# Will this change to a Trainium2 kernel pass its check?

The kernel runs 3 model parts in a row (sdxl, openelm, qwen317) on the 8 cores of one Trainium2 chip. It is written with Tile and Bass and kept as a source tree under src/, which a build step joins into one file. The check builds it, runs it in the instruction-level simulator with the race detector on, and compares the outputs with a reference. The source before the change passes.

## The change

~~~diff
--- a/src/common/stream.py
+++ b/src/common/stream.py
@@ -6,8 +6,6 @@
 def in_columns(tensor, part, source, n=2):
     width = source.shape[-1] // n
     return [(tensor, part[..., width * i:width * i + width], source[..., width * i:width * i + width]) for i in range(n)]
-def by_row(tensor, part, source):
-    return [(tensor, part[:, :, j], source[:, :, j]) for j in range(source.shape[2])]
 class Stream:
     def __init__(self, k, loads):
         self.k, self.loads, self.i = k, loads, 0
--- a/src/openelm/ffn.py
+++ b/src/openelm/ffn.py
@@ -3,7 +3,7 @@
 from src.common.kernel import Act
 from src.common.matmul import gated, partial_sums
 from src.common.order import section
-from src.common.warm import paced, warm
+from src.common.warm import warm
 from src.openelm.config import KT, ROWS, SENT, TOKENS
 from src.qwen317 import rows as intake
 def up(s, banks):
@@ -36,8 +36,7 @@
     with section(k, "openelm_ffn") as s:
         s.act.eng.preload_act_table(Act.Silu)
         intake.start(s)
-        warm(s, 3, "e_ffn")
-        paced(s, 5, "e_ffn")
+        warm(s, 1, "e_ffn")
         s.dve.did(s.dve.eng.memset(t["e_hid"][64:128, len(ROWS) - 1, :], 0.0))
         banks = Banks(s, "e_ffn")
         ready = up(s, banks)
--- a/src/qwen317/config.py
+++ b/src/qwen317/config.py
@@ -1,5 +1,6 @@
 EPS = 1e-6
 KT = 16
+ORDER = [8 * a + 4 * g + j for a in range(2) for j in range(4) for g in range(2)]
 HALF = 384
 HIDDEN = 6
 
--- a/src/qwen317/ffn.py
+++ b/src/qwen317/ffn.py
@@ -6,18 +6,18 @@
 from src.common.order import section
 from src.common.outputs import store
 from src.common.warm import paced, warm
-from src.qwen317.config import HALF, HIDDEN, KT
+from src.qwen317.config import HALF, HIDDEN, ORDER
 def gains(s):
     t = s.k.t
     src = t["q_hR"][:].rearrange("p r (j q n) -> p j q r n", j=4, q=3)
-    out = []
-    for i in range(16):
+    out = {}
+    for n, i in enumerate(ORDER):
         q, j = i // 4, i % 4
         dst, g = t["q_hT"][:, i, :].rearrange("p (r n) -> p r n", r=8), vec(s.k, "qwen317_g_m", 4 * j + q)
-        if i % 2:
-            out.append((s.act, s.act.did(s.act.eng.activation(dst, src[:, j, q % 3], Act.Copy, scale=g))))
+        if n % 2:
+            out[i] = s.act, s.act.did(s.act.eng.activation(dst, src[:, j, q % 3], Act.Copy, scale=g))
         else:
-            out.append((s.dve, s.dve.did(s.dve.eng.tensor_scalar(out=dst, in0=src[:, j, q % 3], scalar1=g, scalar2=None, op0=Alu.mult))))
+            out[i] = s.dve, s.dve.did(s.dve.eng.tensor_scalar(out=dst, in0=src[:, j, q % 3], scalar1=g, scalar2=None, op0=Alu.mult))
     return out
 def up(s, ready):
     k, t, pe, dve = s.k, s.k.t, s.pe, s.dve
@@ -25,10 +25,10 @@
     banks = t.banks("q_ffn", "gated")
     def products(a):
         cols = slice(HALF * a, HALF * a + HALF)
-        for i in range(KT):
+        for i in ORDER:
             pe.wait(*ready[i])
             for ps, w in zip(banks[2 * a:2 * a + 2], ("q_wg", "q_wu")):
-                inst = pe.eng.matmul(ps[:, 0:HALF], t["q_hT"][:, i, :], t[f"{w}{i // 8}"][:, i % 8, cols], start=i == 0, stop=i == KT - 1)
+                inst = pe.eng.matmul(ps[:, 0:HALF], t["q_hT"][:, i, :], t[f"{w}{4 * (i // 8) + i % 4}"][:, i % 8 // 4, cols], start=i == ORDER[0], stop=i == ORDER[-1])
         counts.append(pe.did(inst))
     def hidden(a):
         cols = slice(HALF * a, HALF * a + HALF)
@@ -71,9 +71,9 @@
         s.seal(s.act, s.dve)
         warm(s, 5, "q_ffn")
         paced(s, 7, "q_ffn")
-        s.touch(t.bank("q_ffn", "spare"), "q_wg0", "q_wu0", "q_wg1")
+        s.touch(t.bank("q_ffn", "spare"), *(f"q_wg{i}" for i in range(8)), "q_wu0", "q_wu1")
         down(s, *up(s, gains(s)))
-        s.finished(s.pe, t["q_hT"], t["q_wg0"], t["q_wg1"], t["q_wu0"], t["q_wu1"], t["q_hn"], t["q_hid"], t["q_wdn0"], t["q_wdn1"], t["ident"])
+        s.finished(s.pe, t["q_hT"], *(t[f"q_w{n}{i}"] for n in "gu" for i in range(8)), t["q_hn"], t["q_hid"], t["q_wdn0"], t["q_wdn1"], t["ident"])
         others = k.pair[0], k.pair[2], k.pair[3]
         s.finished(s.act, t["q_hR"], t["q_hT"], t["vecs1"], t["q_sil"], t["epsc"], *others)
         s.finished(s.dve, t["q_hR"], t["q_hT"], t["vecs1"], t["q_sil"], t["q_hn"], t["q_hid"], *others)
--- a/src/qwen317/intake.py
+++ b/src/qwen317/intake.py
@@ -18,8 +18,7 @@
         v, m = rms_turn(s, ps, n, t["ste"], t.bank("q_intake", "small"), t.bank("q_intake", "turned"), EPS, "q_intake")
         out = t["q_hS"][:].rearrange("p (j q) n -> p j q n", j=4)
         dve.wait(pe, m)
-        for j in range(4):
-            n = dve.did(dve.eng.tensor_copy(out[:, j], v[:, j, 0:96].rearrange("p (q n) -> p q n", q=3)[:, :, 0:16]))
+        n = dve.did(dve.eng.tensor_copy(out, v[:, :, 0:96].rearrange("p j (q n) -> p j q n", q=3)[:, :, :, 0:16]))
         s.ready(dve, n, t["q_hS"])
         s.ready(s.act, ffn.total(s), t["y1"])
         dve.wait(pe)
--- a/src/qwen317/loads.py
+++ b/src/qwen317/loads.py
@@ -1,12 +1,12 @@
-from src.common.stream import by_row, in_columns, runs
+from src.common.stream import in_columns, runs
 def loads(k):
     t, ins = k.t, k.ins
     out = {}
-    for i in range(2):
-        for n in ("gate", "up"):
-            w, dst = runs(ins["qwen317_w_" + n], 4, 4), t[f"q_w{n[0]}{i}"]
-            for j, load in enumerate(by_row(dst, dst[:].rearrange("p (g j) n -> p g j n", j=4), w[:, 2 * i:2 * i + 2])):
-                out[f"q_{n}{4 * i + j}"] = [load]
+    for n in ("gate", "up"):
+        w = runs(ins["qwen317_w_" + n], 4, 4)
+        for i in range(8):
+            dst = t[f"q_w{n[0]}{i}"]
+            out[f"q_{n}{i}"] = [(dst, dst[:], w[:, 2 * (i // 4):2 * (i // 4) + 2, i % 4])]
     w = ins["qwen317_w_down"].rearrange("(a p b) n -> a p b n", a=2, b=3)
     for a in range(2):
         for i, load in enumerate(in_columns(t[f"q_wdn{a}"], t[f"q_wdn{a}"][:], w[a])):
--- a/src/qwen317/plan.py
+++ b/src/qwen317/plan.py
@@ -5,8 +5,8 @@
     "q_sum": [("sums", (2, 3), ()), ("spare", (4,), ())],
 }
 REGIONS = [
-    *((f"q_wg{i}", 12288 * i, [128, 8, 768], BF16, "s_rs", "q_ffn") for i in range(2)),
-    *((f"q_wu{i}", 24576 + 12288 * i, [128, 8, 768], BF16, "e_ag", "q_ffn") for i in range(2)),
+    *((f"q_wg{i}", 3072 * i, [128, 2, 768], BF16, "s_rs", "q_ffn") for i in range(8)),
+    *((f"q_wu{i}", 24576 + 3072 * i, [128, 2, 768], BF16, "e_ag", "q_ffn") for i in range(8)),
     *((f"q_wdn{a}", 105472 + 12288 * a, [128, 3, 2048], BF16, "e_rs", "q_ffn") for a in range(2)),
     ("pickQ", 211136, [128, 64], F32, "s_ffn", "q_sum"),
     ("q_hR", 147456, [128, 8, 192], BF16, "q_ag", "q_ffn"),
--- a/src/schedule.py
+++ b/src/schedule.py
@@ -32,12 +32,12 @@
             send_next()
             with section(k, "sums") as s:
                 consts.make_sums(s)
-        stream.go("gate0", sent=["opS0a", "opS0b", "opS0c", "opS1a", "opS1b", "ckvS"])
+        stream.go("gate0", "gate1", sent=["opS0a", "opS0b", "opS0c", "opS1a", "opS1b", "ckvS"])
         cross_kv.halves(k)
         with cross.exchange(k) as exchange:
             rows.first(k)
             exchange.rows()
-            stream.go("gate1", "up0", got=["h2Ra", "h2Rb"], behind=True)
+            stream.go("up0", got=["h2Ra", "h2Rb"], behind=True)
             cross.run(k)
             exchange.sums()
             stream.go("up1", sent=["coS0", "coS1"], got=["coR0", "coR1"])
@@ -47,19 +47,19 @@
             stream.go("down0", "down1", "e_qkv", "e_wo0", "e_wo1", "e_gate", sent=["h3Sa"])
             ffn.run(k)
             exchange.hidden_sums()
-            stream.go("e_wo2", "e_up", sent=["rsS0", "rsS1", "rsS2", "rsS3a", "rsS3b"])
+            stream.go("e_wo2", *q("gate", 0, 1), sent=["rsS0", "rsS1", "rsS2", "rsS3a", "rsS3b"])
             hand_over.run(k)
             exchange.keys()
-            stream.go("e_down", *q("gate", 0, 2), sent=["e_kvS"])
+            stream.go("e_up", "e_down", *q("gate", 1, 2), sent=["e_kvS"])
             e_attn.run(k)
             exchange.next_gather()
         with e_ffn.exchange(k):
-            stream.go(*q("gate", 2, 8), *q("up", 0, 2), sent=["e_hSa", "e_hSb"])
+            stream.go(*q("gate", 2, 8), *q("up", 0, 1), sent=["e_hSa", "e_hSb"])
             e_ffn.run(k)
-        stream.go(*q("up", 2, 6), sent=["e_rsS0", "e_rsS1a", "e_rsS1b"])
+        stream.go(*q("up", 1, 3), sent=["e_rsS0", "e_rsS1a", "e_rsS1b"])
         q_intake.run(k)
         q_ffn.gather(k)
-        stream.go(*q("up", 6, 8), *q("down", 0, 4), behind=True)
+        stream.go(*q("up", 3, 8), *q("down", 0, 4), behind=True)
         q_intake.store_out(k)
         q_ffn.run(k)
         q_ffn.exchange(k)
--- a/src/sdxl/attn.py
+++ b/src/sdxl/attn.py
@@ -106,14 +106,17 @@
         put = source.take()
         warm(s, 3, "attn", "idle", cut=2)
         heads.turn(8)
+        s.pe.wait(s.act, max(put, heads.exp[9]))
+        heads.project(0, (0,), (2,))
+        heads.project(1, (0,), (0, 1))
         heads.mix(1)
         heads.turn(9)
-        s.pe.wait(s.act, max(put, heads.exp[9]))
-        heads.project(0, (0,), (2,))
+        heads.project(0, (1,))
         heads.mix(2)
-        heads.project(0, (1,))
+        heads.project(1, (1,), (0, 1))
         heads.project(0, (2,))
-        heads.project(1, (0, 1, 2))
+        heads.project(1, (2,), (0, 1))
+        heads.project(1, (0, 1, 2), (2, 3))
         warm(s, 2, "attn", "idle", cut=2)
         s.finished(s.pe, "qT", "kTo", "kTr", "qT2", "kTo2", "kTr2", "vo", "vr", "P", "PT", "ident", "mixS", "s_wo", "memT", "s_wckv")
         s.seal(s.act, s.dve)
~~~

## Review

The diff splits q_wg and q_wu into eight tiles each, reorders loads in src/schedule.py and moves matmuls in src/sdxl/attn.py. This look, from the hunk on src/qwen317/ffn.py, asks what stands before the matmuls there and what touch, seal and finished are given.

~~~text
$ cat -n src/qwen317/ffn.py | sed -n '1,80p'
1	from src.common.arena import BF16
2	from src.common.consts import vec
3	from src.common.exchange import ALL, all_gather, issue, to_owners, to_rank_zero
4	from src.common.kernel import Act, Alu
5	from src.common.matmul import accumulate, gated
6	from src.common.order import section
7	from src.common.outputs import store
8	from src.common.warm import paced, warm
9	from src.qwen317.config import HALF, HIDDEN, KT
10	def gains(s):
11	    t = s.k.t
12	    src = t["q_hR"][:].rearrange("p r (j q n) -> p j q r n", j=4, q=3)
13	    out = []
14	    for i in range(16):
15	        q, j = i // 4, i % 4
16	        dst, g = t["q_hT"][:, i, :].rearrange("p (r n) -> p r n", r=8), vec(s.k, "qwen317_g_m", 4 * j + q)
17	        if i % 2:
18	            out.append((s.act, s.act.did(s.act.eng.activation(dst, src[:, j, q % 3], Act.Copy, scale=g))))
19	        else:
20	            out.append((s.dve, s.dve.did(s.dve.eng.tensor_scalar(out=dst, in0=src[:, j, q % 3], scalar1=g, scalar2=None, op0=Alu.mult))))
21	    return out
22	def up(s, ready):
23	    k, t, pe, dve = s.k, s.k.t, s.pe, s.dve
24	    counts, done = [], {}
25	    banks = t.banks("q_ffn", "gated")
26	    def products(a):
27	        cols = slice(HALF * a, HALF * a + HALF)
28	        for i in range(KT):
29	            pe.wait(*ready[i])
30	            for ps, w in zip(banks[2 * a:2 * a + 2], ("q_wg", "q_wu")):
31	                inst = pe.eng.matmul(ps[:, 0:HALF], t["q_hT"][:, i, :], t[f"{w}{i // 8}"][:, i % 8, cols], start=i == 0, stop=i == KT - 1)
32	        counts.append(pe.did(inst))
33	    def hidden(a):
34	        cols = slice(HALF * a, HALF * a + HALF)
35	        gate, up_ = ((None, ps[:, 0:HALF], counts[a]) for ps in banks[2 * a:2 * a + 2])
36	        n = gated(s, None, gate, up_, t["q_sil"][:, a, :], 0, t["q_hn"][:, cols], Act.Silu)
37	        pe.wait(dve, n)
38	        if a:
39	            s.ready(dve, n, k.pair[1])
40	        ps = t.bank("q_ffn", "turned", a).bitcast(BF16)[:, 0:HALF].rearrange("p (b n) -> p b n", b=3)
41	        for b in range(3):
42	            inst = pe.eng.transpose(ps[:, b, :], t["q_hn"][:, HALF * a + b:HALF * a + HALF:3], t["ident"][:, :])
43	        n = dve.take(pe, pe.did(inst), t["q_hid"][:, 3 * a:3 * a + 3, :], ps)
44	        done.update({3 * a + b: (dve, n) for b in range(3)})
45	    products(0)
46	    products(1)
47	    s.touch(t.bank("q_ffn", "spare"), "q_wdn0")
48	    hidden(0)
49	    return done, lambda: hidden(1)
50	def down(s, ready, second):
51	    t, half = s.k.t, HIDDEN // 2
52	    banks = [t.bank("q_ffn", "down", n) for n in range(4)]
53	    part = lambda n, steps, **ends: accumulate(s, banks[n], lambda i: t["q_hid"][:, i, :], lambda i: t[f"q_wdn{i // half}"][:, i % half, 512 * n:512 * n + 512],
54	                                               steps, ready=ready, **ends)
55	    part(0, range(half), last=False)
56	    second()
57	    for n in range(1, 4):
58	        part(n, range(half), last=False)
59	    for n in range(4):
60	        lane, out = (s.dve, s.act)[n % 2], t[f"q_rsS{n}"]
61	        s.ready(lane, lane.take(s.pe, part(n, range(half, HIDDEN), first=False), out[:], banks[n]), out)
62	def gather(k):
63	    t = k.t
64	    all_gather(k, [(t["q_hR"][:], t["q_hS"][:].rearrange("p a n -> p (a n)"))], 4, output=(t["y1R"], t["y1"]))
65	def run(k):
66	    t = k.t
67	    with section(k, "qwen_ffn") as s:
68	        s.act.eng.preload_act_table(Act.Silu)
69	        s.early(s.act, t["q_hT"][:, 1, 0:1], t["q_sil"][:, 0, 0:1])
70	        s.early(s.dve, t["q_hT"][:, 0, 0:1], t["q_hn"][:, 0:1])
71	        s.seal(s.act, s.dve)
72	        warm(s, 5, "q_ffn")
73	        paced(s, 7, "q_ffn")
74	        s.touch(t.bank("q_ffn", "spare"), "q_wg0", "q_wu0", "q_wg1")
75	        down(s, *up(s, gains(s)))
76	        s.finished(s.pe, t["q_hT"], t["q_wg0"], t["q_wg1"], t["q_wu0"], t["q_wu1"], t["q_hn"], t["q_hid"], t["q_wdn0"], t["q_wdn1"], t["ident"])
77	        others = k.pair[0], k.pair[2], k.pair[3]
78	        s.finished(s.act, t["q_hR"], t["q_hT"], t["vecs1"], t["q_sil"], t["epsc"], *others)
79	        s.finished(s.dve, t["q_hR"], t["q_hT"], t["vecs1"], t["q_sil"], t["q_hn"], t["q_hid"], *others)
80	def exchange(k):
~~~

The lines show s.early on s.act at q_hT[:, 1, 0:1] (line 69), while the new ORDER 0, 4, 1, 5 gives slice 1 to s.dve in gains. From line 69 this look follows the import of section: what do early, seal, touch, ready and finished do in src/common/order.py?

~~~text
$ cat -n src/common/order.py | sed -n '1,80p'
1	from contextlib import contextmanager
2	from concourse import mybir
3	class Lane:
4	    def __init__(self, name, eng, sem):
5	        self.name, self.eng, self.sem = name, eng, sem
6	        self.start()
7	    def start(self):
8	        self.n, self.seen = 0, {}
9	    def did(self, inst):
10	        inst.then_inc(self.sem, 1)
11	        self.n += 1
12	        return self.n
13	    def wait(self, lane, n=None):
14	        n = lane.n if n is None else n
15	        if self.seen.get(lane.name, 0) < n:
16	            self.eng.wait_ge(lane.sem, n)
17	            self.seen[lane.name] = n
18	    def copy(self, out, src, scale=None):
19	        if self.name == "act":
20	            return self.did(self.eng.copy(out, src) if scale is None else self.eng.activation(out, src, mybir.ActivationFunctionType.Copy, scale=scale))
21	        if scale is None:
22	            return self.did(self.eng.tensor_copy(out, src))
23	        return self.did(self.eng.tensor_scalar(out=out, in0=src, scalar1=scale, scalar2=None, op0=mybir.AluOpType.mult))
24	    def take(self, pe, n, out, src, scale=None):
25	        self.wait(pe, n)
26	        return self.copy(out, src, scale)
27	class Section:
28	    def __init__(self, k, done):
29	        self.k, self.done, self.last, self.sealed = k, done, [], []
30	        self.pe, self.act, self.dve, self.pool = (k.lanes[n] for n in ("pe", "act", "dve", "pool"))
31	        for lane in k.lanes.values():
32	            lane.start()
33	    def ready(self, lane, n, *tensors):
34	        self.done.setdefault((lane.sem, n), []).extend(t[:] for t in tensors)
35	    def finished(self, lane, *tensors):
36	        self.last.append((lane, [self.k.t[t] if isinstance(t, str) else t for t in tensors]))
37	    def early(self, lane, *parts):
38	        for part in parts:
39	            if lane.name == "act":
40	                lane.did(lane.eng.copy(part, self.k.t["epsc"][0:part.shape[0], 0:1]))
41	            else:
42	                lane.did(lane.eng.memset(part, 0.0))
43	        lane.wait(lane)
44	    def touch(self, bank, *tensors):
45	        for t in tensors:
46	            col = self.k.t[t][:, 0, 0:1]
47	            self.pe.eng.matmul(bank[0:1, 0:1], col, col, start=True, stop=True)
48	    def seal(self, *lanes):
49	        self.sealed += lanes
50	    def close(self):
51	        for lane in self.sealed:
52	            mark = self.k.t["seal_" + lane.name]
53	            lane.did(lane.eng.copy(mark[:], self.k.t["epsc"][0:1, 0:1]) if lane.name == "act" else lane.eng.memset(mark[:], 0.0))
54	            self.finished(lane, mark)
55	        for lane, tensors in self.last:
56	            self.ready(lane, lane.n, *tensors)
57	@contextmanager
58	def section(k, name):
59	    done = {}
60	    with k.tc.tile_critical(name=name, done=done):
61	        s = Section(k, done)
62	        yield s
63	        s.close()
~~~

order.py lines 37-43 show that early is a real write on its lane followed by a wait of that lane on itself; no cross-lane wait. Hazards opened: (a) s.act early write and s.dve gain write of q_hT slice 1; (b) weight bytes shared with a live tile; (c) queue order in src/schedule.py; (d) PSUM groups, P reads in src/sdxl/attn.py. Following tile_critical at line 60: how does the library place waits and order accesses inside it?

~~~text
$ grep -rnE 'tile_critical|class .*[Rr]ace|def .*race|vector_clock|happens.before' lib/concourse
(library or docs, not printed)
~~~

For hazards (b) and (c), from the hunks on src/schedule.py: in what order do the streams, sections and exchanges stand, and which sent and got tiles gate each load?

~~~text
$ cat -n src/schedule.py | sed -n '1,80p'
1	from src.common import consts, setup
2	from src.common.order import section
3	from src.common.stream import Stream
4	from src.openelm import attn as e_attn, ffn as e_ffn, hand_over, loads as e_loads, plan as e_plan, tables
5	from src.qwen317 import ffn as q_ffn, intake as q_intake, loads as q_loads, plan as q_plan
6	from src.sdxl import attn, cross, cross_kv, ffn, loads as s_loads, plan as s_plan, qkv, rows
7	STEPS = ["setup", "s_self", "s_ckv", "s_mix", "s_oproj", "s_cq", "s_rows", "s_ag", "s_ffn", "s_rs", "e_in", "e_kv", "e_attn", "e_ag", "e_ffn", "e_rs",
8	         "q_in", "q_ag", "q_ffn", "q_rs", "q_sum", "end"]
9	def plan(k):
10	    for table in (consts.REGIONS, s_plan.REGIONS, e_plan.REGIONS, q_plan.REGIONS):
11	        k.t.place_all(table)
12	    for table in (s_plan.BANKS, e_plan.BANKS, q_plan.BANKS):
13	        k.t.plan_banks(table)
14	    return Stream(k, s_loads.loads(k) | e_loads.loads(k) | q_loads.loads(k))
15	def q(what, a, b):
16	    return [f"q_{what}{i}" for i in range(a, b)]
17	def run(k):
18	    stream = plan(k)
19	    with k.tc.manual_schedule():
20	        setup.load_first(k)
21	        stream.go("x", "qkv")
22	        with section(k, "constants") as s:
23	            consts.make(s)
24	        stream.go("ckv", "wo")
25	        setup.load_rows(k)
26	        stream.go("wcq", "wco")
27	        qkv.run(k)
28	        qkv.exchange(k)
29	        with attn.exchange(k) as send_next:
30	            setup.load(k)
31	            attn.run(k)
32	            send_next()
33	            with section(k, "sums") as s:
34	                consts.make_sums(s)
35	        stream.go("gate0", sent=["opS0a", "opS0b", "opS0c", "opS1a", "opS1b", "ckvS"])
36	        cross_kv.halves(k)
37	        with cross.exchange(k) as exchange:
38	            rows.first(k)
39	            exchange.rows()
40	            stream.go("gate1", "up0", got=["h2Ra", "h2Rb"], behind=True)
41	            cross.run(k)
42	            exchange.sums()
43	            stream.go("up1", sent=["coS0", "coS1"], got=["coR0", "coR1"])
44	            rows.last(k)
45	            exchange.gather()
46	            setup.burst(k, "small_tables", k.pool, tables.small_loads(k))
47	            stream.go("down0", "down1", "e_qkv", "e_wo0", "e_wo1", "e_gate", sent=["h3Sa"])
48	            ffn.run(k)
49	            exchange.hidden_sums()
50	            stream.go("e_wo2", "e_up", sent=["rsS0", "rsS1", "rsS2", "rsS3a", "rsS3b"])
51	            hand_over.run(k)
52	            exchange.keys()
53	            stream.go("e_down", *q("gate", 0, 2), sent=["e_kvS"])
54	            e_attn.run(k)
55	            exchange.next_gather()
56	        with e_ffn.exchange(k):
57	            stream.go(*q("gate", 2, 8), *q("up", 0, 2), sent=["e_hSa", "e_hSb"])
58	            e_ffn.run(k)
59	        stream.go(*q("up", 2, 6), sent=["e_rsS0", "e_rsS1a", "e_rsS1b"])
60	        q_intake.run(k)
61	        q_ffn.gather(k)
62	        stream.go(*q("up", 6, 8), *q("down", 0, 4), behind=True)
63	        q_intake.store_out(k)
64	        q_ffn.run(k)
65	        q_ffn.exchange(k)
66	        q_ffn.store_out(k)
~~~

The schedule puts q_up0 in the e_ffn stream, q_up1 and q_up2 next, q_up3 to q_up7 last; the grep pointed to lib/concourse/tile_rust.pyi lines 673 and 849 for tile_critical. This look asks whether entering a tile_critical body orders its lanes among themselves or makes each wait for its inputs.

~~~text
$ cat -n lib/concourse/tile_rust.pyi | sed -n '845,905p'
(library or docs, not printed)
~~~

The schedule look left open who shares the q_wg and q_wu bytes. From the REGIONS hunk on src/qwen317/plan.py: which regions are placed in the arena, at which offsets and for which steps?

~~~text
$ grep -rnE '\[128, .*(BF16|F32), "|^ +\(+f?"[a-zA-Z_0-9{}]+", .*\[' src
src/sdxl/plan.py:14:    ("s_wq", 0, [128, 10, 320], BF16, "setup", "s_self"),
src/sdxl/plan.py:15:    ("s_wk", 6400, [128, 10, 320], BF16, "setup", "s_self"),
src/sdxl/plan.py:16:    ("s_wv", 12800, [128, 10, 320], BF16, "setup", "s_self"),
src/sdxl/plan.py:17:    ("s_wckv", 19200, [128, 2, 16, 160], BF16, "setup", "s_self"),
src/sdxl/plan.py:18:    ("s_wo", 29440, [128, 3, 1280], BF16, "setup", "s_self"),
src/sdxl/plan.py:19:    *((f"opS0{c}", 47360 + 1024 * i, [128, n], BF16, "s_self", "s_mix") for i, (c, n) in enumerate(zip("abc", (512, 512, 256)))),
src/sdxl/plan.py:20:    *((f"opS1{c}", 49920 + 1280 * i, [128, 640], BF16, "s_self", "s_mix") for i, c in enumerate("ab")),
src/sdxl/plan.py:21:    ("s_wcq", 60160, [128, 10, 640], BF16, "setup", "s_rows"),
src/sdxl/plan.py:22:    ("s_wco", 72960, [128, 5, 1280], BF16, "setup", "s_rows"),
src/sdxl/plan.py:23:    ("s_wg", 0, [128, 10, 640], BF16, "s_mix", "s_ffn"),
src/sdxl/plan.py:24:    ("s_wu", 12800, [128, 10, 640], BF16, "s_mix", "s_ffn"),
src/sdxl/plan.py:25:    ("s_wdn", 111360, [128, 5, 1280], BF16, "s_mix", "s_ffn"),
src/sdxl/plan.py:26:    ("stl", 105088, [128, 20], F32, "s_rows", "s_rows"),
src/sdxl/plan.py:27:    ("resid", 133376, [128, 640], F32, "s_oproj", "end"),
src/sdxl/plan.py:28:    ("rows7", 135936, [128, 640], BF16, "setup", "e_in"),
src/sdxl/plan.py:29:    ("norm4", 25600, [128, 4, 640], BF16, "s_rows", "s_rows"),
src/sdxl/plan.py:30:    ("xg", 105472, [128, 640], F32, "s_rows", "s_rows"),
src/sdxl/plan.py:31:    *((f"opR{m}", 37120 + 2560 * m, [128, 1280], BF16, "s_self", "s_oproj") for m in range(2)),
src/sdxl/plan.py:32:    ("ckvR", 141312, [128, 8, 320], BF16, "s_self", "s_mix"),
src/sdxl/plan.py:33:    *((f"h3R{c}", a, [128, 8, 128 * n], BF16, "s_oproj", "s_ffn") for c, a, n in (("a", 146432, 1), ("b", 148480, 2), ("c", 152576, 2))),
src/sdxl/plan.py:34:    ("rsRa", 156672, [128, 3840], BF16, "s_oproj", "e_in"),
src/sdxl/plan.py:35:    ("rsRb", 164352, [128, 1280], BF16, "s_oproj", "e_in"),
src/sdxl/plan.py:36:    ("y0R", 166912, [128, 8, 640], BF16, "s_oproj", "end"),
src/sdxl/plan.py:37:    *((f"x{j}", 156672 + 2560 * j, [128, 1280], BF16, "setup", "s_self") for j in range(2)),
src/sdxl/plan.py:38:    *((f"xn{j}", 161792 + 2560 * j, [128, 1280], BF16, "s_self", "s_self") for j in range(2)),
src/sdxl/plan.py:39:    ("st1", 132608, [128, 64], F32, "s_self", "s_self"),
src/sdxl/plan.py:40:    ("st2", 132864, [128, 30], F32, "s_self", "s_self"),
src/sdxl/plan.py:41:    ("hT", 177152, [128, 10, 256], BF16, "s_self", "s_self"),
src/sdxl/plan.py:42:    *((name, a, [128, 2, 256], BF16, "s_self", "s_self") for name, a in (("qT", 187392), ("kTo", 188928), ("kTr", 190464))),
src/sdxl/plan.py:44:    ("vo", 192000, [128, 2, 320], BF16, "s_self", "s_self"),
src/sdxl/plan.py:45:    ("vr", 193280, [128, 2, 320], BF16, "s_self", "s_self"),
src/sdxl/plan.py:46:    ("P", 194560, [128, 4, 512], BF16, "s_self", "s_self"),
src/sdxl/plan.py:47:    ("PT", 198656, [128, 3, 4, 256], BF16, "s_self", "s_self"),
src/sdxl/plan.py:48:    ("mixS", 52480, [128, 3, 256], BF16, "setup", "s_self"),
src/sdxl/plan.py:49:    ("xr", 204800, [128, 640], BF16, "setup", "s_oproj"),
src/sdxl/plan.py:50:    ("mem", 111360, [128, 2048], BF16, "setup", "s_self"),
src/sdxl/plan.py:51:    ("memT", 115456, [128, 16, 128], BF16, "s_self", "s_self"),
src/sdxl/plan.py:52:    ("ckvS", 138752, [128, 320], BF16, "s_self", "s_mix"),
src/sdxl/plan.py:53:    ("ckT", 92160 + 1280, [128, 5, 128], BF16, "s_rows", "s_rows"),
src/sdxl/plan.py:54:    ("c_xn", 94720, [128, 640], BF16, "s_rows", "s_rows"),
(131 lines in all)
~~~

Lines 845 to 905 of tile_rust.pyi showed only the signature of tile_critical, so ordering inside it stays open. The region grep stopped at src/sdxl/plan.py: s_wg and s_wu sit from 0 to 25600, live to s_ffn. Next from the import of plan in src/schedule.py: which openelm regions share 0 to 49152 while q_wg (from s_rs) or q_wu (from e_ag) live?

~~~text
$ cat -n src/openelm/plan.py | sed -n '1,70p'
1	from src.common.arena import F32, BF16
2	BANKS = {
3	    "e_in": [("picked", (0,), ()), ("small", (1,), ()), ("turned", (2,), ()), ("spare", (3,), ()), ("products", (4, 5), ()), ("sums", (6, 7), ()),
4	             ("kv_turned", (1,), ("small",)), ("q_turned", (2,), ("turned",))],
5	    "e_attn": [("scores", (0, 1, 2), ()), ("spare", (5,), ()), ("turned", (3, 4, 5), ("spare",)), ("values", (6,), ()), ("sums", (7,), ()),
6	               ("mixed", (6, 0, 3), ("values", "scores", "turned")), ("small", (1,), ("scores",)), ("rows_turned", (2,), ("scores",))],
7	    "e_ffn": [("picked", (7,), ()), ("spare", (6,), ()), ("ring", tuple(range(7)), ("spare",))],
8	}
9	REGIONS = [
10	    ("e_wq", 25600, [128, 12, 768], BF16, "s_ag", "e_in"),
11	    ("e_wkv", 44032, [128, 2, 12, 192], BF16, "s_ag", "e_in"),
12	    ("e_wo", 53248, [128, 6, 1536], BF16, "s_ag", "e_attn"),
13	    ("e_wg", 71680, [128, 12, 448], BF16, "s_ag", "e_ffn"),
14	    ("e_wu", 82432, [128, 12, 448], BF16, "s_rs", "e_ffn"),
15	    ("e_wdn", 93184, [128, 4, 1536], BF16, "s_ag", "e_ffn"),
16	    ("e_tab", 207360, [96, 2, 5, 64], F32, "s_ffn", "e_in"),
17	    ("e_mask", 209920, [128, 256], BF16, "s_ffn", "e_attn"),
18	    ("e_cs", 210688, [96, 2, 32], BF16, "s_ag", "s_ffn"),
19	    ("e_g", 210816, [96, 2, 64], BF16, "s_ag", "s_ffn"),
20	    ("e_iq", 211072, [128, 1], F32, "s_ag", "s_ffn"),
21	    ("e_ik", 206080, [128, 256], BF16, "s_ffn", "s_ffn"),
22	    ("kvR", 125952, [128, 8, 3, 32], BF16, "s_oproj", "e_attn"),
23	    ("e_hRa", 127488, [128, 8, 128], BF16, "s_oproj", "e_ffn"),
24	    ("e_hRb", 141312, [128, 8, 256], BF16, "s_oproj", "e_ffn"),
25	    ("e_rsRa", 156672, [128, 1536], BF16, "e_rs", "q_in"),
26	    ("e_rsRb", 159744, [128, 1536], BF16, "e_rs", "q_in"),
27	    ("y1R", 61440, [128, 8, 384], BF16, "e_ffn", "end"),
28	    ("ste", 132352, [128, 32], F32, "e_in", "q_in"),
29	    ("rows_bf", 177152, [128, 512], BF16, "e_in", "q_in"),
30	    ("squares", 193536, [128, 512], BF16, "e_in", "q_in"),
31	    ("diag", 211392, [128, 128], BF16, "e_in", "q_in"),
32	    ("e_hT", 178176, [128, 12, 32], BF16, "e_in", "e_in"),
33	    ("e_q5", 179200, [96, 5, 64], F32, "e_in", "e_in"),
34	    ("e_qr", 186880, [96, 5, 64], F32, "e_in", "e_in"),
35	    ("e_tmp", 180480, [96, 2, 5, 64], F32, "e_in", "e_in"),
36	    ("e_rot", 183040, [96, 6, 64], BF16, "e_in", "e_in"),
37	    ("e_kvS", 183808, [128, 96], BF16, "e_in", "e_kv"),
38	    ("e_qT", 184064, [64, 3, 128], BF16, "e_in", "e_attn"),
39	    ("e_v", 184832, [128, 3, 2, 64], BF16, "e_attn", "e_attn"),
40	    ("e_P", 185600, [128, 3, 256], BF16, "e_attn", "e_attn"),
41	    ("e_sq", 185600, [96, 5, 64], F32, "e_in", "e_in"),
42	    ("e_PT", 187392, [128, 3, 2, 128], BF16, "e_attn", "e_attn"),
43	    ("e_mT", 188928, [128, 6, 32], BF16, "e_attn", "e_attn"),
44	    ("e_hSa", 189440, [128, 4, 32], BF16, "e_attn", "e_ag"),
45	    ("e_hSb", 189696, [128, 8, 32], BF16, "e_attn", "e_ag"),
46	    ("e_hid", 190208, [128, 4, 256], BF16, "e_ffn", "e_ffn"),
47	    ("e_sil", 192512, [128, 2, 256], BF16, "e_ffn", "e_ffn"),
48	    ("e_rsS0", 194560, [128, 1536], BF16, "e_ffn", "e_rs"),
49	    *((f"e_rsS1{c}", 197632 + 1536 * i, [128, 768], BF16, "e_ffn", "e_rs") for i, c in enumerate("ab")),
50	    ("y1", 200704, [128, 384], BF16, "q_in", "end"),
51	]
~~~

For hazard (d), from the hunk on src/sdxl/attn.py: which bank and accumulation group does heads.project write, and which mixS slices does each moved call need?

~~~text
$ cat -n src/sdxl/attn.py | sed -n '45,124p'
45	            lane, cols = (s.act, s.dve)[j], slice(128 * j, 128 * j + 128)
46	            n = lane.take(s.pe, self.turned[u], t["PT"][:, 2, :, cols], pt[:, :, cols])
47	            if j:
48	                self.put[hd] = lane, n
49	            else:
50	                s.pe.wait(lane, n)
51	        elif j:
52	            lane = s.dve if hd % 2 else s.act
53	            if hd >= 2:
54	                lane.wait(s.pe, self.mixed)
55	            self.put[hd] = lane, lane.take(s.pe, self.turned[u], t["PT"][:, hd % 2], pt)
56	    def mix(self, i):
57	        s, t, m = self.s, self.s.k.t, SLOTS[i]
58	        heads = range(2 * i, 2 * i + m // 64)
59	        for hd in heads:
60	            s.pe.wait(*self.put[hd])
61	        if i:
62	            s.pe.wait(s.act, self.mixes[i - 1])
63	        mp = t.bank("attn", "mixed", i)[:, 0:256]
64	        for kt in range(4):
65	            v = (t["vo"], t["vr"])[kt // 2][:, kt % 2, :]
66	            for hd in heads:
67	                p = 64 * (hd % 2)
68	                inst = s.pe.eng.matmul(mp[p:p + 64, :], v[:, 64 * hd:64 * hd + 64], t["PT"][:, (0, 1, 0, 1, 2)[hd], kt, :], start=kt == 0, stop=kt == 3)
69	        self.mixed = s.pe.did(inst)
70	        order = lambda ap, axes: ap.rearrange(f"p ({axes}) -> p r m t", r=8, m=2)
71	        self.mixes[i] = s.act.take(s.pe, self.mixed, order(t["mixS"][0:m, i, :], "m r t"), order(mp[0:m, :], "r m t"))
72	    def project(self, m, slots, only=range(4)):
73	        s, t = self.s, self.s.k.t
74	        for n, (ps, (name, at, a, width)) in enumerate(zip(t.banks("attn", f"out{m}"), CHUNKS[m])):
75	            if n not in only:
76	                continue
77	            for i in slots:
78	                s.pe.wait(s.act, self.mixes[i])
79	                inst = s.pe.eng.matmul(ps[:, 0:width], t["mixS"][:, i, 128 * m:128 * m + 128], t["s_wo"][:, i, a:a + width], start=i == 0, stop=i == 2)
80	            if slots[-1] == 2:
81	                lane = (s.dve, s.act)[(n + m) % 2]
82	                s.ready(lane, lane.take(s.pe, s.pe.did(inst), t[name][:, at:at + width], ps[:, 0:width]), t[name])
83	def run(k):
84	    t = k.t
85	    with section(k, "attn") as s:
86	        s.early(s.act, t["st2"][:, 1:2], t["P"][:, 0, 0:1])
87	        s.early(s.dve, t["st2"][:, 0:1])
88	        make_pairs(s)
89	        heads, source = Heads(s), cross_kv.Products(s)
90	        heads.scores(0)
91	        heads.scores(1)
92	        warm(s, 7, "attn", cut=4)
93	        heads.normalize(0)
94	        for u in range(2, 10):
95	            heads.scores(u)
96	            if u < 4:
97	                warm(s, 1 + u % 2, "attn")
98	            source.go((0, 0, 0, 3, 3, 3, 2, 3, 2, 0)[u])
99	            if u > 7:
100	                heads.project(0, (0,), (u - 8,))
101	            heads.normalize(u - 1)
102	            heads.turn(u - 2)
103	            if u == 6:
104	                heads.mix(0)
105	        heads.normalize(9)
106	        put = source.take()
107	        warm(s, 3, "attn", "idle", cut=2)
108	        heads.turn(8)
109	        heads.mix(1)
110	        heads.turn(9)
111	        s.pe.wait(s.act, max(put, heads.exp[9]))
112	        heads.project(0, (0,), (2,))
113	        heads.mix(2)
114	        heads.project(0, (1,))
115	        heads.project(0, (2,))
116	        heads.project(1, (0, 1, 2))
117	        warm(s, 2, "attn", "idle", cut=2)
118	        s.finished(s.pe, "qT", "kTo", "kTr", "qT2", "kTo2", "kTr2", "vo", "vr", "P", "PT", "ident", "mixS", "s_wo", "memT", "s_wckv")
119	        s.seal(s.act, s.dve)
120	        s.finished(s.act, "P", "PT", "mixS", "st2", "epsc", *k.pair)
121	        s.finished(s.dve, "P", "PT", "st2", *k.pair)
122	def exchange(k):
123	    t = k.t
124	    return around(k, [cross_kv.sends(k)] + pieces_to_owners([(t["opR0"], [(512 * i, t["opS0" + c]) for i, c in enumerate("abc")]), (t["opR1"], [(0, t["opS1a"]), (640, t["opS1b"])])]))
~~~

The ordering inside tile_critical is still open. From order.py line 60: what do the docs say of waits and accesses within a tile_critical body, its entry and its done map?

~~~text
$ grep -rnE tile_critical docs
(library or docs, not printed)
~~~

The region lists answer hazard (b) by steps: e_wq and e_wkv end at e_in, q_wu begins at e_ag; s_wg and s_wu end at s_ffn, q_wg begins at s_rs. The docs grep pointed to 02-tile.md lines 118 to 140. For hazard (a): what orders the lanes inside a section with done, and where do entry waits stand?

~~~text
$ cat -n docs/trainium-docs/programming-models/02-tile.md | sed -n '116,165p'
(library or docs, not printed)
~~~

For hazard (d), project at attn.py lines 72 to 82 starts a group at i == 0 and holds it to i == 2. From the banks call at line 74: which PSUM banks do out0 and out1 share with scores, turned, mixed and products in src/sdxl/plan.py?

~~~text
$ cat -n src/sdxl/plan.py | sed -n '1,13p'
1	from src.common.arena import F32, BF16
2	BANKS = {
3	    "ln1": [("turned", (0, 1, 2), ()), ("vectors", (7,), ()), ("spare", (6,), ())],
4	    "qkv": [("spare", (6,), ()), ("k", (4, 5), ()), ("v", (7, 0), ()), ("q", (1, 2), ()), ("last", (3,), ()), ("mem", (4, 5), ("k",))],
5	    "attn": [("scores", (0, 1), ()), ("turned", (2, 3), ()), ("mixed", (4, 4, 4), ()), ("spare", (7,), ()), ("product", (6,), ()),
6	             ("out0", (5, 7, 6), ("product", "spare")), ("out1", (0, 1, 3, 2), ("scores", "turned")), ("idle", (4,), ("mixed",))],
7	    "rows": [("sums", (0, 1), ()), ("spread", (2, 3, 4, 5), ()), ("small", (2,), ("spread",)),
8	             ("keys_turned", (7,), ()), ("turned", (3, 2, 7), ("spread", "small", "keys_turned")), ("next", (4, 5), ("spread",)), ("spare", (6,), ())],
9	    "cross": [("next", (4, 5), ()), ("queries", (6, 7, 6, 7), ()), ("scores", (0, 1, 2, 3), ()), ("spare", (7,), ("queries",)),
10	              ("turned", (0, 1, 2, 3), ("scores",)), ("mixed", (6, 7, 6, 7), ("queries", "spare")), ("theirs", (2, 3), ("turned",))],
11	    "ffn": [("spare", (7,), ()), ("vectors", (6,), ()), ("ring", tuple(range(8)), ("spare", "vectors"))],
12	}
13	REGIONS = [
~~~

From heads.turn, heads.exp and CHUNKS used in lines 74 to 112 of attn.py: who reads the scores and turned banks, and which counts does exp[9] carry?

~~~text
$ cat -n src/sdxl/attn.py | sed -n '1,45p'
1	from src.common.arena import BF16
2	from src.common.consts import make_pairs
3	from src.common.exchange import around, pieces_to_owners
4	from src.common.order import section
5	from src.common.softmax import divide, exponentials, minus_max
6	from src.common.warm import warm
7	from src.sdxl import cross_kv
8	from src.sdxl.config import SLOTS
9	CHUNKS = ((("opS0a", 0, 0, 512), ("opS0b", 0, 512, 512), ("opS0c", 0, 1024, 256)),
10	          (("opS1a", 0, 0, 512), ("opS1a", 512, 512, 128), ("opS1b", 0, 640, 512), ("opS1b", 512, 1152, 128)))
11	class Heads:
12	    def __init__(self, s):
13	        self.s = s
14	        self.exp, self.norm, self.turned, self.put, self.mixes = {}, {}, {}, {}, {}
15	    def cols(self, u):
16	        st = self.s.k.t["st2"]
17	        return st[:, 3 * u:3 * u + 1], st[:, 3 * u + 1:3 * u + 2], st[:, 3 * u + 2:3 * u + 3]
18	    def scores(self, u):
19	        s, t = self.s, self.s.k.t
20	        hd, j = u // 2, u % 2
21	        i, rows, cols = hd // 2, slice(64 * (hd % 2), 64 * (hd % 2) + 64), slice(128 * j, 128 * j + 128)
22	        q, *keys = (t[x][:] for x in ("qT2", "kTo2", "kTr2")) if hd == 4 else (t[x][rows, i, :] for x in ("qT", "kTo", "kTr"))
23	        ps, (nmax, tot, _) = t.bank("attn", "scores", u % 2), self.cols(u)
24	        if u > 1:
25	            s.pe.wait(s.act, self.exp[u - 2])
26	        for half in range(2):
27	            inst = s.pe.eng.matmul(ps[:, 256 * half:256 * half + 256], q[:, cols], keys[half], start=True, stop=True)
28	        n = minus_max(s, s.pe.did(inst), ps, nmax)
29	        if u >= 4:
30	            s.act.wait(s.pe, self.turned[u - 4])
31	        self.exp[u] = exponentials(s, n, [ps], [t["P"][:, u % 4, :]], nmax, tot)
32	    def normalize(self, u):
33	        _, tot, inv = self.cols(u)
34	        self.norm[u] = divide(self.s, self.exp[u], [self.s.k.t["P"][:, u % 4, :]], tot, inv)
35	    def turn(self, u):
36	        s, t, hd, j = self.s, self.s.k.t, u // 2, u % 2
37	        pt = t.bank("attn", "turned", hd % 2).bitcast(BF16).rearrange("p (k n) -> p k n", k=4)
38	        s.pe.wait(s.dve, self.norm[u])
39	        if hd >= 2:
40	            s.pe.wait(*self.put[hd - 2])
41	        for kt in range(4):
42	            inst = s.pe.eng.transpose(pt[:, kt, 128 * j:128 * j + 128], t["P"][:, u % 4, 128 * kt:128 * kt + 128], t["ident"][:, :])
43	        self.turned[u] = s.pe.did(inst)
44	        if hd == 4:
45	            lane, cols = (s.act, s.dve)[j], slice(128 * j, 128 * j + 128)
~~~

Banks: out1 chunks 0 and 1 lie in scores banks 0 and 1, guarded by exp[9] at attn.py line 111; chunks 2 and 3 lie in 3 and 2 and follow mix(2). The docs lines answer (a): Tile adds no waits between instructions of one body. Question to the check: does the s.act early write race with the s.dve gain write of q_hT slice 1?

## Verdict

1. The new ORDER begins 0, 4, 1, 5. gains now gives even positions to s.dve, so slices 0 to 3 and 8 to 11 are written by s.dve, and 4 to 7 and 12 to 15 by s.act.
2. src/qwen317/ffn.py line 69 is unchanged: s.act writes q_hT[:, 1, 0:1] early. Before, slice 1 was odd, so s.act also wrote its gain, behind the self-wait at order.py line 43.
3. Now s.dve writes slice 1. Lines 69 to 74 and gains show no wait of s.dve on s.act, and Tile adds none between the instructions of one tile_critical body. Wait entries for q_hR cover work before the section, not the early write. Two engines write the same bytes unordered. This risk weighs most and fires.
4. Weights: tile 4 * (i // 8) + i % 4, slot i % 8 // 4 matches the load of groups 2 * (i // 4) onward, column i % 4. The regions are 3072 apart; s_wg and s_wu end at s_ffn, before q_wg and q_wu begin; e_wq and e_wkv end at e_in, before q_wu begins. No overlap is seen there.
5. src/sdxl/attn.py: chunks 0 and 1 of out1 use scores banks 0 and 1 after the wait for exp[9]; chunks 2 and 3 use banks 3 and 2 after mix(2), which waits on put. Closed.
6. Queue order in src/schedule.py: src/common/stream.py, the arrival waits and the merged copy in intake.py were not read; open, weighed as less likely.

Forecast: data race.

## The check

~~~text
tile_stack_sdxl_openelm_qwen317.py: 42 modules, 1944 lines
E   concourse.bass_interp.WorkerRaceCondition: Worker process crashed during simulation: 1 (exit code 1), 2 (exit code 1), 3 (exit code 1), 4 (exit code 1), 5 (exit code 1), 6 (exit code 1), 7 (exit code 1), 8 (exit code 1)
E   Worker 1 raised bass_rust.RaceCondition: Single-core race (core 0)
E   WRITE(timed_kernel/q_hT_260) without proper synchronization with prior op WRITE(timed_kernel/q_hT_260) which is Activation instruction #140, but this WRITE is only synchronized with Activation instructions through #137.
E   Prior Instruction I-7418 : ACT TensorCopy wait:S[lane_act]>=139 out=[dt.bfloat16@timed_kernel/q_hT_260_set+128:[[2048, 128], [1, 1]]] in=[dt.float32@timed_kernel/epsc_101_set:[[2, 128], [1, 1]]]  update:S[lane_act]++1 layer=timed_kernel
E   Current Instruction I-7467 : DVE TensorScalarPtr out=[dt.bfloat16@timed_kernel/q_hT_260_set+128:[[2048, 128], [1, 128]]] in=[dt.bfloat16@timed_kernel/q_hR_256_set+48:[[1536, 128], [192, 8], [1, 16]], dt.float32@timed_kernel/vecs1_98_set+38:[[50, 128], [1, 1]]] op0=AluOpType.mult reverse0=False op1=AluOpType.bypass reverse1=False apply_transpose=False is_tensor_scalar_addr=False is_scalar_tensor_tensor=False is_tensor_tensor_scan=False negate_second_output=False  update:S[lane_dve]++1 layer=timed_kernel
E   Prior WRITE AP: PhysicalAccessPattern(ap=[[2048, 128], [1, 1]], offset=128, dtype=dt.bfloat16, dynamic_ap_info=None, memref='timed_kernel/q_hT_260', memsetref='timed_kernel/q_hT_260_set', shape_register=None, bass_ap=None)
E   Current WRITE AP: PhysicalAccessPattern(ap=[[2048, 128], [1, 128]], offset=128, dtype=dt.bfloat16, dynamic_ap_info=None, memref='timed_kernel/q_hT_260', memsetref='timed_kernel/q_hT_260_set', shape_register=None, bass_ap=None)
E   Shadow view of prior WRITE:2056
E   Shadow view of current WRITE:195
E   Prior Instruction Traceback:
E     File "test_sim_stack_sdxl_openelm_qwen317.py", line 1161, in test_tile_stack_sdxl_openelm_qwen317
E       _rtest()
E     File "test_sim_stack_sdxl_openelm_qwen317.py", line 867, in test_tile_stack_sdxl_openelm_qwen317
E       _ret = tile_stack_sdxl_openelm_qwen317_kernel(tc, ins, outs)
E     File "src/main.py:14, in tile_stack_sdxl_openelm_qwen317_kernel
E       schedule__run(common_kernel__Kernel(tc, ins, outs, schedule__STEPS))
E     File "src/schedule.py:64, in schedule__run
E       qwen317_ffn__run(k)
E     File "src/qwen317/ffn.py:69, in qwen317_ffn__run
E       s.early(s.act, t["q_hT"][:, 1, 0:1], t["q_sil"][:, 0, 0:1])
E     File "src/common/order.py:40, in early
E       lane.did(lane.eng.copy(part, self.k.t["epsc"][0:part.shape[0], 0:1]))
E   Current Instruction Traceback:
E     File "test_sim_stack_sdxl_openelm_qwen317.py", line 1161, in test_tile_stack_sdxl_openelm_qwen317
E       _rtest()
E     File "test_sim_stack_sdxl_openelm_qwen317.py", line 867, in test_tile_stack_sdxl_openelm_qwen317
E       _ret = tile_stack_sdxl_openelm_qwen317_kernel(tc, ins, outs)
E     File "src/main.py:14, in tile_stack_sdxl_openelm_qwen317_kernel
E       schedule__run(common_kernel__Kernel(tc, ins, outs, schedule__STEPS))
E     File "src/schedule.py:64, in schedule__run
E       qwen317_ffn__run(k)
E     File "src/qwen317/ffn.py:75, in qwen317_ffn__run
E       qwen317_ffn__down(s, *qwen317_ffn__up(s, qwen317_ffn__gains(s)))
E     File "src/qwen317/ffn.py:20, in qwen317_ffn__gains
E       out[i] = s.dve, s.dve.did(s.dve.eng.tensor_scalar(out=dst, in0=src[:, j, q % 3], scalar1=g, scalar2=None, op0=common_kernel__Alu.mult))
E   caused by RuntimeError: in instruction I-7467: OpDebugInfo(OpDebugInfoData { op_name: None, tensorizer_id: None, filename: Some("tile_stack_sdxl_openelm_qwen317.py"), lineno: Some(1110), bass_funcname: Some("qwen317_ffn__gains"), kernel_name: Some("test_tile_stack_sdxl_openelm_qwen317:timed_kernel"), 
E   (The other workers' errors are in this exception's `raised`, and on stderr.)
1 failed
~~~

## Finding the cause

The check answers the question: the ACT early write of q_hT at offset 128 and the DVE gain write at line 20 race. Slice 1 now belongs to s.dve, slice 4 to s.act. Does the kernel pass once the ACT early write touches a slice that ACT itself fills?

The race detector names two writes of q_hT at element offset 128, which is slice 1 at 128 elements a slice. The first is the ACT copy of s.early, src/qwen317/ffn.py line 69 through src/common/order.py line 40; the second is the DVE tensor_scalar of gains, src/qwen317/ffn.py line 20. The message says that DVE is synchronized with ACT only through instruction 137, and the early copy is 140. The change set this off with "for n, i in enumerate(ORDER)" and "if n % 2": ORDER starts 0, 4, 1, so slice 1 has position 2 and went from ACT to DVE, while line 69 kept slice 1 on ACT. Position 1, the first that ACT fills, is now slice 4. An early write there is followed by the wait of ACT on itself at order.py line 43.

~~~diff
--- a/src/qwen317/ffn.py
+++ b/src/qwen317/ffn.py
@@ -66,7 +66,7 @@
     t = k.t
     with section(k, "qwen_ffn") as s:
         s.act.eng.preload_act_table(Act.Silu)
-        s.early(s.act, t["q_hT"][:, 1, 0:1], t["q_sil"][:, 0, 0:1])
+        s.early(s.act, t["q_hT"][:, ORDER[1], 0:1], t["q_sil"][:, 0, 0:1])
         s.early(s.dve, t["q_hT"][:, 0, 0:1], t["q_hn"][:, 0:1])
         s.seal(s.act, s.dve)
         warm(s, 5, "q_ffn")
~~~

The reported race on q_hT goes away, since the early ACT write and the ACT gain write of slice 4 are on one lane with its self-wait between them. The kernel likely passes; the queue order of the new loads in src/schedule.py remains the main doubt.

~~~text
tile_stack_sdxl_openelm_qwen317.py: 42 modules, 1944 lines
Relative error of output 0 in the simulator: 4.930e-03
Relative error of output 1 in the simulator: 6.193e-03
Relative error of output 2 in the simulator: 7.274e-03
1 passed
~~~

## Why

In src/qwen317/ffn.py, run has s.act write one column of slice 1 of q_hT through s.early. Before the change, gains also filled slice 1 on s.act. The new ORDER starts 0, 4, 1, so the gain write of slice 1 moves to s.dve, with no wait on the early write. The check reported a RaceCondition between the ACT TensorCopy from early and the DVE TensorScalarPtr from gains, both at offset 128 of q_hT. With the early write moved to slice ORDER[1], which is 4 and which s.act fills, and nothing else altered, the kernel passed.

In the source before the change and in the version that passed, each early write to q_hT lay in a slice that the same lane later filled; in the failing version slice 1 was written by two lanes.

Read before the verdict: src/qwen317/ffn.py:1-80, src/common/order.py:1-80, src/schedule.py:1-80, lib/concourse/tile_rust.pyi:845-905, src/openelm/plan.py:1-70, src/sdxl/attn.py:45-124, docs/trainium-docs/programming-models/02-tile.md:116-165, src/sdxl/plan.py:1-13, src/sdxl/attn.py:1-45.
